# Will this change to a Trainium2 kernel pass its check?

The kernel runs 3 model parts in a row (pythia1b, helium, granmoe) on the 8 cores of one Trainium2 chip. It is written with Tile and Bass and kept as a source tree under src/, which a build step joins into one file. The check builds it, runs it in the instruction-level simulator with the race detector on, and compares the outputs with a reference. The source before the change passes.

## The change

~~~diff
--- a/src/helium/down.py
+++ b/src/helium/down.py
@@ -39,4 +39,5 @@
                 finish(k, s, e, nc.scalar, made.bank(e), made.out(e), done, aside)
     s.frees(done, *p.w_down, *p.hid)
     made.close()
+    return aside
 
--- a/src/pythia1b/fold.py
+++ b/src/pythia1b/fold.py
@@ -23,6 +23,7 @@
     k.mark["acc"] = there
     s.frees(done, recv)
     s.frees(there, out, acc, p.bias, p.xct)
+    return there
 def early(k, s, t):
     p = k.py
     recv, out = p.recv[EARLY][t], p.own[EARLY][t]
--- a/src/pythia1b/plan.py
+++ b/src/pythia1b/plan.py
@@ -48,8 +48,8 @@
         self.y = [a("late", 6144 + 3072 * j, f"y{j}", [P, 8, HALF], BF, (0, 9)) for j in range(2)]
         self.own = [[a("small", 6144 + 768 * (1 - h) + 384 * j, f"own{h}{j}", shape, BF, (5, 11)) for j in range(2)] for h, shape in enumerate(([P, 2, Q], [P, HALF]))]
         self.seen = a("const", 1824, "seen", [1, 16], BF, (0, 1))
-        self.acc = [a("early", 29824, "acc0", [P, 4, HALF], F32, (10, 10)), a("early", 56320, "acc1", [P, 4, HALF], F32, (6, 6))]
-        self.first_rows = a("small", 384, "first_rows", [Q, 1, 256], BF, (10, 11))
+        self.acc = [a("early", 29824, "acc0", [P, 4, HALF], F32, (9, 10)), a("early", 56320, "acc1", [P, 4, HALF], F32, (6, 6))]
+        self.first_rows = a("small", 384, "first_rows", [Q, 1, 256], BF, (9, 11))
         self.rows = [a("mlp", 20480, "rows01", [Q, 8, 256], BF, (10, 11)), a("small", 8448, "rows1", [Q, 2, 1, 256], BF, (6, 11))]
         self.all_first_rows = k.nc.dram_tensor("all_first_rows", [Q, 8, 256], BF)
         self.late_rows = k.nc.dram_tensor("late_rows", [Q, 2, 8, 256], BF)
--- a/src/schedule.py
+++ b/src/schedule.py
@@ -108,29 +108,30 @@
         def odd_rows():
             gains.extend(helium_norm.gains(k, s, 1))
             totals.append(helium_norm.squares(k, s, 1, totals[0]))
-        between = {4: lambda _: early_tile(k, s, 0),
-                   5: lambda _: early_tile(k, s, 1),
-                   6: lambda _: early_tile(k, s, 2),
-                   7: lambda _: (odd_rows(), early_tile(k, s, 3)),
-                   9: lambda _: totals.append(helium_norm.root(k, s, totals[1])),
+        between = {4: lambda _: (early_tile(k, s, 0), early_tile(k, s, 1)),
+                   5: lambda _: early_tile(k, s, 2),
+                   6: lambda _: (early_tile(k, s, 3), early_tile(k, s, 4)),
+                   7: lambda _: (odd_rows(), early_tile(k, s, 5)),
+                   8: lambda _: early_tile(k, s, 6),
+                   9: lambda _: (totals.append(helium_norm.root(k, s, totals[1])), early_tile(k, s, 7)),
                    10: lambda _: rows.turn(k, s, p.own[LATE], (0, 1), p.rows[LATE], p.rows[LATE][:, :, 0]),
-                   11: lambda mark: (output.zeros(k, s, mark), early_tile(k, s, 4)),
-                   12: lambda _: early_tile(k, s, 5)}
+                   11: lambda mark: output.zeros(k, s, mark)}
         made = gate.products(k, s, gains, between)
         gate.finish(k, s, made, totals[2])
         nc.scalar.preload_act_table(ACT.Sqrt)
+    k.x.scatter_parts(p.recv[EARLY][0][:], p.part[EARLY][0][:])
     rows.send(k, p.late_rows, p.rows[LATE])
     with Section(k) as s:
-        down.early(k, s, 0, range(6, 8))
-    k.x.scatter_parts(p.recv[EARLY][0][:], p.part[EARLY][0][:])
-    with Section(k) as s:
         down.early(k, s, 1, range(4))
-        helium_down.grid(k, s)
+        folded = fold.early_on_dve(k, s, 0)
+        wait(nc.sync, helium_down.grid(k, s))
+        rows.turn_half(k, s, p.own[EARLY][0], p.first_rows, nc.scalar, folded)
     k.x.scatter_parts(k.he.recv24[:], k.he.part24[:])
+    rows.send_half(k, p.all_first_rows, p.first_rows)
+    rows.store(k, [ENG.SP], rows.both(nc.sync, [p.rows[LATE]], p.late_rows, k.outs[0][192:384, :]))
     with Section(k) as s:
         helium_down.tiles(k, s, (8, 10), (nc.scalar,))
         turned = keys.pairs(k, s, range(6))
-        fold.early_on_dve(k, s, 0)
         helium_down.tiles(k, s, (12, 14), (nc.scalar,))
         turned += keys.pairs(k, s, range(6, 12))
         helium_down.tiles(k, s, (9,))
@@ -156,7 +157,6 @@
     scalar = k.nc.scalar
     granmoe_project.seen(k)
     with Section(k) as s:
-        rows.turn_half(k, s, p.own[EARLY][0], p.first_rows, scalar)
         down.early(k, s, 1, (4,))
         h, squared = granmoe_norm.rows(k, s)
         wait(k.nc.sync, h)
@@ -167,9 +167,9 @@
         new, marks = granmoe_project.turn(k, s, there)
         folded = helium_fold.tile_on_dve(k, s, 0)
         down.early(k, s, 1, (7,))
-    rows.send_half(k, p.all_first_rows, p.first_rows)
     k.x.scatter_parts(p.recv[EARLY][1][:], p.part[EARLY][1][:])
-    rows.store(k, [ENG.SP], rows.both(k.nc.sync, [p.rows[LATE]], p.late_rows, out[0][192:384, :]))
+    rows.store(k, [ENG.SP], [(k.nc.sync, p.first_rows[:, 0], out[0][0:96, 0:256]),
+                            (k.nc.sync, p.all_first_rows[:, 1:8].rearrange("p r f -> p (r f)"), out[0][0:96, 256:])])
     with Section(k) as s:
         powers = granmoe_scores.emit(k, s, turned, *marks)
         rows.turn(k, s, he.own, (0,), he.rows[0], he.rows[0][:, :, 0], folded, engine=scalar)
@@ -188,8 +188,6 @@
         output.project(k, s, there)
     rows.send(k, he.all_rows[:, :, :, 128:256], he.rows[1])
     output.send(k)
-    rows.store(k, [ENG.SP], [(k.nc.sync, p.first_rows[:, 0], out[0][0:96, 0:256]),
-                            (k.nc.sync, p.all_first_rows[:, 1:8].rearrange("p r f -> p (r f)"), out[0][0:96, 256:])])
     with Section(k) as s:
         folded = fold.early(k, s, 1)
         warm.fill(k, s, 5)
~~~

## Review

The diff moves the scatter of p.part[EARLY][0], early tiles, the fold and the first_rows send within src/schedule.py. What order do the sections around these hunks have?

~~~text
$ cat -n src/schedule.py | sed -n '60,139p'
60	        project.turn_values(k, s)
61	        for one in rest:
62	            scores.divide(k, s, *one)
63	        late.steps(2)
64	        mix.turn(k, s, LATE)
65	        late.steps(2)
66	        mix.values(k, s, LATE)
67	        late.steps(1)
68	        mix.turn(k, s, EARLY)
69	        late.steps(1)
70	        mix.values(k, s, EARLY)
71	        late.finish()
72	        s.frees(k.mark["scores"], p.q, p.k)
73	    with Section(k) as s:
74	        tables.residual(k, s)
75	        rotation.spread(k, s)
76	    rotation.emit(k)
77	    with Section(k) as s:
78	        down.grid(k, s, LATE, EVEN)
79	    k.x.scatter_parts(p.recv[LATE][0][:], p.part[LATE][0][:])
80	    with Section(k) as s:
81	        down.tiles(k, s, LATE, ODD)
82	    k.x.scatter_parts(p.recv[LATE][1][:], p.part[LATE][1][:])
83	def late_exchange(k):
84	    p = k.py
85	    with Section(k) as s:
86	        first = up.product(k, s, EARLY, 0)
87	        fold.late(k, s, 0)
88	        up.finish(k, s, EARLY, 0, *first)
89	        up.tiles(k, s, EARLY, (1, 2, 3))
90	        fold.late(k, s, 1)
91	    for j in range(2):
92	        k.x.gather_tiles(p.y[j][:], p.own[LATE][j][:])
93	def helium(k):
94	    nc, p = k.nc, k.py
95	    with Section(k) as s:
96	        more = [(k, s, EARLY, f, *up.product(k, s, EARLY, f)) for f in range(4, 8)]
97	        done, gains = more[-1][-1], []
98	        for which, rest in ((range(0, 2), more[:3]), (range(2, 4), more[3:]), (range(4, 8), [])):
99	            gains += helium_norm.gains(k, s, 0, which)
100	            for one in rest:
101	                up.finish(*one)
102	        odd_weights(k, s, gains[0], done)
103	        nc.scalar.preload_act_table(ACT.Sqrt)
104	        wait(nc.scalar, done)
105	        totals = [helium_norm.squares(k, s, 0)]
106	        keys.pad(k, s)
107	        k.stream.run(s, granmoe_load.cache(k, "k", 6) + granmoe_load.projections(k) + granmoe_load.cache(k, "v", 6))
108	        def odd_rows():
109	            gains.extend(helium_norm.gains(k, s, 1))
110	            totals.append(helium_norm.squares(k, s, 1, totals[0]))
111	        between = {4: lambda _: early_tile(k, s, 0),
112	                   5: lambda _: early_tile(k, s, 1),
113	                   6: lambda _: early_tile(k, s, 2),
114	                   7: lambda _: (odd_rows(), early_tile(k, s, 3)),
115	                   9: lambda _: totals.append(helium_norm.root(k, s, totals[1])),
116	                   10: lambda _: rows.turn(k, s, p.own[LATE], (0, 1), p.rows[LATE], p.rows[LATE][:, :, 0]),
117	                   11: lambda mark: (output.zeros(k, s, mark), early_tile(k, s, 4)),
118	                   12: lambda _: early_tile(k, s, 5)}
119	        made = gate.products(k, s, gains, between)
120	        gate.finish(k, s, made, totals[2])
121	        nc.scalar.preload_act_table(ACT.Sqrt)
122	    rows.send(k, p.late_rows, p.rows[LATE])
123	    with Section(k) as s:
124	        down.early(k, s, 0, range(6, 8))
125	    k.x.scatter_parts(p.recv[EARLY][0][:], p.part[EARLY][0][:])
126	    with Section(k) as s:
127	        down.early(k, s, 1, range(4))
128	        helium_down.grid(k, s)
129	    k.x.scatter_parts(k.he.recv24[:], k.he.part24[:])
130	    with Section(k) as s:
131	        helium_down.tiles(k, s, (8, 10), (nc.scalar,))
132	        turned = keys.pairs(k, s, range(6))
133	        fold.early_on_dve(k, s, 0)
134	        helium_down.tiles(k, s, (12, 14), (nc.scalar,))
135	        turned += keys.pairs(k, s, range(6, 12))
136	        helium_down.tiles(k, s, (9,))
137	        helium_fold.last_rows(k, s)
138	    k.x.send(k.gr.y1[:], k.he.own24[:], repeat="R p t -> S p R t")
139	    k.x.scatter_parts(k.he.recv[0][:], k.he.part[0][:])
~~~

Lines 111 to 137 showed the old section order, and that early tiles 6 and 7 had a section of their own; early_tile itself was not shown. What memory, with what stage lifetimes, do src/pythia1b/plan.py lines near the acc0 and first_rows changes lay out?

~~~text
$ cat -n src/pythia1b/plan.py | sed -n '1,75p'
1	from src.common.names import BF, F32, P
2	from src.pythia1b.config import FF_TILES, HALF, K, Q, ROWS
3	class Plan:
4	    def __init__(self, k):
5	        a = k.arena.place
6	        self.w_k = a("early", 0, "w_k", [P, K, 256], BF, (0, 2))
7	        self.w_q = a("early", 8192, "w_q", [P, K, 256], BF, (0, 2))
8	        self.w_v = a("early", 16384, "w_v", [P, K, 256], BF, (0, 2))
9	        self.x = [a("early", 24576 + 4096 * i, f"x{i}", [P, 2048], BF, (0, 1)) for i in range(3)]
10	        self.xt = a("early", 36864, "xt", [P, K, ROWS], BF, (1, 2))
11	        self.ha = a("early", 49152, "ha", [P, K, ROWS + 2], BF, (1, 2))
12	        self.hm = a("hm", 0, "hm", [P, K, ROWS + 2], BF, (1, 6))
13	        self.w_o = a("mlp", 0, "w_o", [P, 2, 2048], BF, (0, 10))
14	        self.w_up = [a("mlp", 8192 * (1 + i), f"w_up{i}", [P, 4, 1024], BF, (0, 6)) for i in range(4)]
15	        self.w_down = [a("mlp", 8192 * (5 + i), f"w_down{i}", [P, 2, 2048], BF, (0, 10)) for i in range(4)]
16	        self.stats = a("att", 14208, "stats", [P, 2, 4, 6], F32, (1, 2))
17	        self.sums = a("att", 14400, "sums", [P, 2], F32, (1, 2))
18	        self.junk = a("att", 5376, "junk", [P, 2048], BF, (1, 1))
19	        self.mv = a("att", 14496, "mv", [P, 2, 3], F32, (1, 2))
20	        self.var = a("att", 14528, "var", [P, 2, 2], F32, (1, 2))
21	        self.split = a("att", 14560, "split", [P, 2, 2, 3], BF, (1, 2))
22	        self.mean = a("part", 6144, "mean_bc", [P, ROWS], F32, (2, 8))
23	        self.root = a("part", 7680, "root_bc", [P, ROWS], F32, (2, 8))
24	        self.tmp = [a("part", 9216 + 1536 * i, f"tmp{i}", [P, ROWS], F32, (2, 2)) for i in range(2)]
25	        self.pre = [a("part", 9216 + 768 * i, f"pre{i}", [P, HALF], F32, (3, 8)) for i in range(4)]
26	        self.folded = a("const", 1632, "folded", [P, 14, 2], F32, (2, 6))
27	        self.up_bias = a("const", 1760, "up_bias", [P, FF_TILES, 2], F32, (2, 6))
28	        self.soft = a("const", 1536, "soft", [Q, 4, 4], F32, (3, 4))
29	        self.bias = a("const", 1600, "bias_od", [P, 2], F32, (0, 11))
30	        self.xc = a("att", 2304, "xc", [P, 3, 256], BF, (1, 6))
31	        self.angle_rows = a("att", 1536, "angle_rows", [Q, 2, P], BF, (0, 1))
32	        self.angles = a("part", 2048, "angles", [Q, 4, 4, 32], BF, (0, 2))
33	        self.xct = a("att", 0, "xct", [P, 2, ROWS], BF, (0, 11))
34	        self.cos = a("att", 3840, "cos", [64, ROWS], BF, (0, 2))
35	        self.sin = a("att", 4608, "sin", [64, ROWS], BF, (0, 2))
36	        self.k = a("att", 5376, "k", [P, 2, ROWS], BF, (2, 4))
37	        self.q = a("att", 6912, "q", [P, 2, ROWS], BF, (2, 4))
38	        self.v = a("att", 8448, "v", [P, 3, 256], BF, (2, 4))
39	        self.vt = a("part", 0, "vt", [P, 2, ROWS], BF, (2, 4))
40	        self.turn = a("att", 9984, "turn", [64, 2, ROWS], F32, (2, 2))
41	        self.p = [a("att", 9984 + 768 * i, f"p{i}", [Q, ROWS], BF, (3, 4)) for i in range(4)]
42	        self.pt = [a("att", 3840, "pt_early", [P, 2, HALF], BF, (4, 4)), a("att", 13056, "pt_late", [P, 3, HALF], BF, (4, 4))]
43	        self.mix = [a("att", 1536, "mix_early", [P, 2, HALF], BF, (4, 10)), a("att", 4608, "mix_late", [P, 2, HALF], BF, (4, 5))]
44	        self.hid = [[a("hid", 3072 * (1 - h) + 384 * f, f"hid{h}{f}", [P, HALF], BF, (4, 5) if h else (6, 10)) for f in range(FF_TILES)] for h in range(2)]
45	        self.part = [[a("part", at + 3072 * j, f"part{h}{j}", [P, 8, HALF], BF, life) for j in range(2)] for h, (at, life) in enumerate(((6144, (8.5, 11)), (0, (5, 6))))]
46	        self.recv = [None, [a("late", 3072 * j, f"recv1{j}", [P, 8, HALF], BF, (0, 6)) for j in range(2)]]
47	        self.recv[0] = [a(*at, f"recv0{j}", [P, 8, HALF], BF, life) for j, (at, life) in enumerate(((("att", 2304), (7, 11)), (("late", 6144), (10, 11))))]
48	        self.y = [a("late", 6144 + 3072 * j, f"y{j}", [P, 8, HALF], BF, (0, 9)) for j in range(2)]
49	        self.own = [[a("small", 6144 + 768 * (1 - h) + 384 * j, f"own{h}{j}", shape, BF, (5, 11)) for j in range(2)] for h, shape in enumerate(([P, 2, Q], [P, HALF]))]
50	        self.seen = a("const", 1824, "seen", [1, 16], BF, (0, 1))
51	        self.acc = [a("early", 29824, "acc0", [P, 4, HALF], F32, (10, 10)), a("early", 56320, "acc1", [P, 4, HALF], F32, (6, 6))]
52	        self.first_rows = a("small", 384, "first_rows", [Q, 1, 256], BF, (10, 11))
53	        self.rows = [a("mlp", 20480, "rows01", [Q, 8, 256], BF, (10, 11)), a("small", 8448, "rows1", [Q, 2, 1, 256], BF, (6, 11))]
54	        self.all_first_rows = k.nc.dram_tensor("all_first_rows", [Q, 8, 256], BF)
55	        self.late_rows = k.nc.dram_tensor("late_rows", [Q, 2, 8, 256], BF)
~~~

The diff of src/schedule.py moves the scatter into p.recv[EARLY][0] and, in later hunks, the first_rows stores across sections. What do the helper early_tile, the sections after line 139 and the final stores look like?

~~~text
$ cat -n src/schedule.py | sed -n '140,215p'
140	    with Section(k) as s:
141	        helium_down.tiles(k, s, range(11, 16, 2))
142	    k.x.scatter_parts(k.he.recv[1][:], k.he.part[1][:])
143	    return turned
144	def early_tile(k, s, j):
145	    wait(k.nc.tensor, k.mark["hid", EARLY, 7])
146	    down.early(k, s, 0, (j,))
147	def odd_weights(k, s, here, up_done):
148	    wait(k.nc.sync, here)
149	    marks = k.stream.run(s, helium_load.gate_up(k, 1))
150	    for half in range(2):
151	        k.mark["weights", 8 + 4 * half] = marks[2 * half:2 * half + 2]
152	    wait(k.nc.sync, up_done)
153	    k.stream.run(s, helium_load.down(k) + granmoe_load.output(k))
154	def granmoe(k, turned):
155	    p, he, out = k.py, k.he, k.outs
156	    scalar = k.nc.scalar
157	    granmoe_project.seen(k)
158	    with Section(k) as s:
159	        rows.turn_half(k, s, p.own[EARLY][0], p.first_rows, scalar)
160	        down.early(k, s, 1, (4,))
161	        h, squared = granmoe_norm.rows(k, s)
162	        wait(k.nc.sync, h)
163	        down.early(k, s, 1, (5,))
164	        root = granmoe_norm.root(k, s, squared)
165	        there = granmoe_project.emit(k, s, h, root)
166	        down.early(k, s, 1, (6,))
167	        new, marks = granmoe_project.turn(k, s, there)
168	        folded = helium_fold.tile_on_dve(k, s, 0)
169	        down.early(k, s, 1, (7,))
170	    rows.send_half(k, p.all_first_rows, p.first_rows)
171	    k.x.scatter_parts(p.recv[EARLY][1][:], p.part[EARLY][1][:])
172	    rows.store(k, [ENG.SP], rows.both(k.nc.sync, [p.rows[LATE]], p.late_rows, out[0][192:384, :]))
173	    with Section(k) as s:
174	        powers = granmoe_scores.emit(k, s, turned, *marks)
175	        rows.turn(k, s, he.own, (0,), he.rows[0], he.rows[0][:, :, 0], folded, engine=scalar)
176	    rows.send(k, he.all_rows[:, :, :, 0:128], he.rows[0])
177	    with Section(k) as s:
178	        product = helium_fold.product(k, s, 1)
179	        warm.fill(k, s, 8)
180	        there = granmoe_scores.divide(k, s, powers)
181	        folded = helium_fold.finish(k, s, 1, *product)
182	        there = granmoe_mix.turn(k, s, there)
183	        wait(k.nc.sync, there)
184	        rows.turn(k, s, he.own, (1,), he.rows[1], he.rows[1][:, :, 0], folded, engine=scalar)
185	        warm.fill(k, s, 3)
186	        there = granmoe_mix.values(k, s, [*there, new])
187	        warm.fill(k, s, 5)
188	        output.project(k, s, there)
189	    rows.send(k, he.all_rows[:, :, :, 128:256], he.rows[1])
190	    output.send(k)
191	    rows.store(k, [ENG.SP], [(k.nc.sync, p.first_rows[:, 0], out[0][0:96, 0:256]),
192	                            (k.nc.sync, p.all_first_rows[:, 1:8].rearrange("p r f -> p (r f)"), out[0][0:96, 256:])])
193	    with Section(k) as s:
194	        folded = fold.early(k, s, 1)
195	        warm.fill(k, s, 5)
196	        rows.turn_half(k, s, p.own[EARLY][1], p.rows[EARLY], k.nc.vector, folded)
197	    rows.send_half(k, p.rows[EARLY], p.rows[EARLY])
198	def ends(k):
199	    p, gr, he, outs = k.py, k.gr, k.he, k.outs
200	    with Section(k) as s:
201	        warm.fill(k, s, 30)
202	        output.finish(k, s)
203	    k.nc.scalar.dma_start(out=outs[2][:, :], in_=gr.rows[:])
204	    seen(k, *(t[:] for t in (gr.keys, gr.v, gr.w_q, gr.w_kv, gr.w_o, gr.angle_row, k.vectors[1].rows, *p.recv[EARLY], *he.recv, he.recv24, gr.y1)), p.all_first_rows[:, :, :])
205	    rows.store(k, [ENG.SP], [*rows.both(k.nc.sync, he.rows, he.all_rows, outs[1]),
206	                            (k.nc.sync, p.rows[EARLY][:].rearrange("p r f -> p (r f)"), outs[0][96:192, :])])
207	    seen(k, *(t[:] for t in (k.vectors[0].rows, *p.x, p.y[1], gr.recv, p.rows[EARLY], gr.rows)), *(t[:, :, :, :] for t in (p.late_rows, he.all_rows)))
208	def seen(k, *landed):
209	    sync = k.nc.sync
210	    sync.keepalive_nop([sync.lower_ap(ap) for ap in landed])
~~~

Lines 123 to 197 of src/schedule.py showed early_tile, the old sections and both store positions. Hazards from the diff: acc0 and first_rows lifetimes, the earlier scatter while part00 is unread or recv00 overwrites, the exchange counts behind rows.send, send_half and store, and DVE or SP order. What do the row functions count and wait for?

~~~text
$ cat -n src/common/rows.py | sed -n '1,70p'
1	from src.common import evacuate, transpose
2	from src.common.names import P
3	Q = 96
4	def turn_half(k, s, own, rows, engine, *marks):
5	    bank = k.banks.next(s)
6	    done = transpose.into(k, bank, [(bank.b[0:Q, P * j:P * (j + 1)], own[:, j]) for j in range(2)], P, *marks)
7	    s.frees(evacuate.copy(k, engine, bank, done, rows[:, 0], bank.b[0:Q, 0:2 * P]), rows)
8	    s.frees(done, own)
9	def send_half(k, dst, src):
10	    k.x.send_home([dst[:, :, :]], lambda r: [(dst[:, r], src[:, 0])])
11	def turn(k, s, own, which, rows, out, *marks, engine=None):
12	    nc, n = k.nc, len(which)
13	    bank = k.banks.next(s)
14	    pairs = [(bank.b[0:Q, P * (n * t + i):P * (n * t + i + 1)], own[j][:, Q * t:Q * (t + 1)]) for t in range(2) for i, j in enumerate(which)]
15	    done = transpose.into(k, bank, pairs, P, *marks)
16	    src = bank.b[0:Q, 0:2 * P * n].rearrange("p (t f) -> p t f", t=2)
17	    there = evacuate.copy(k, engine or nc.vector, bank, done, out, src)
18	    s.frees(done, *(own[j] for j in which))
19	    s.frees(there, rows)
20	def send(k, dst, src):
21	    k.x.send_home([dst[:, :, :, :]], lambda r: [(dst[:, t, r, :], src[:, t, 0, :]) for t in range(2)])
22	def store(k, engines, stores):
23	    for _ in k.x.at_home(*engines):
24	        for queue, rows, out in stores:
25	            if len(rows.shape) == 3 and len(out.shape) == 2:
26	                out = out.rearrange("(t p) n -> p t n", p=Q)
27	            queue.dma_start(out=out, in_=rows)
28	def both(queue, own, rows, out):
29	    n = own[0].shape[-1]
30	    mine = [(queue, t[:, :, 0], out[:, n * i:n * (i + 1)]) for i, t in enumerate(own)]
31	    return [*mine, (queue, rows[:, :, 1:8].rearrange("p t r f -> p t (r f)"), out[:, n * len(own):])]
~~~

The schedule calls k.x.scatter_parts, k.x.send and k.x.gather_tiles, whose definitions were not shown. Where are they and the Section class defined, and where does the arena's place method lie?

~~~text
$ grep -rnE 'def (scatter_parts|send|send_half|gather_tiles|place|frees|wait|store|turn_half|turn|early_on_dve|__enter__|__exit__)\b|^class |k\.x = ' src
src/schedule.py:23:        k.x = Exchange(k, [t[:] for t in targets] + [t[:, :, :, :] for t in (k.py.late_rows, k.he.all_rows)] + [k.py.all_first_rows[:, :, :]], 18)
src/common/arena.py:15:class Arena:
src/common/arena.py:28:    def place(self, region, at, name, shape, dtype, phases):
src/common/banks.py:2:class Bank:
src/common/banks.py:8:class Banks:
src/common/stream.py:3:class Stream:
src/common/order.py:1:class Count:
src/common/order.py:19:def wait(engine, *marks):
src/common/order.py:25:class Section:
src/common/order.py:28:    def __enter__(self):
src/common/order.py:37:    def frees(self, mark, *tensors):
src/common/order.py:43:    def __exit__(self, *exc):
src/common/setup.py:5:def place(k):
src/common/rows.py:4:def turn_half(k, s, own, rows, engine, *marks):
src/common/rows.py:9:def send_half(k, dst, src):
src/common/rows.py:11:def turn(k, s, own, which, rows, out, *marks, engine=None):
src/common/rows.py:20:def send(k, dst, src):
src/common/rows.py:22:def store(k, engines, stores):
src/common/vectors.py:6:class Vectors:
src/common/vectors.py:23:    def turn(self, s, landed=None):
src/common/matmul.py:10:class Grid:
src/common/exchange.py:6:class Exchange:
src/common/exchange.py:14:    def send(self, dst, src, **pattern):
src/common/exchange.py:19:    def scatter_parts(self, dst, src):
src/common/exchange.py:21:    def gather_tiles(self, dst, src):
src/common/kernel.py:6:class Kernel:
src/pythia1b/mix.py:4:def turn(k, s, half):
src/pythia1b/norm.py:18:def turn(k, s, i, h, reader):
src/pythia1b/plan.py:3:class Plan:
src/pythia1b/fold.py:17:def early_on_dve(k, s, t):
src/pythia1b/up.py:12:class Late:
src/pythia1b/rotary.py:8:def turn(k, s, t, there, swap, angles):
src/granmoe/mix.py:5:def turn(k, s, there):
src/granmoe/output.py:21:def send(k):
src/granmoe/project.py:19:def turn(k, s, there):
src/granmoe/plan.py:3:class Plan:
src/build.py:43:class Module:
src/build.py:181:    def place(name):
src/helium/plan.py:3:class Plan:
~~~

The grep placed Exchange in src/common/exchange.py, and src/common/rows.py lines 9 to 27 showed that send and store pass through send_home and at_home. What do those count?

~~~text
$ cat -n src/common/exchange.py | sed -n '1,70p'
1	from concourse import bass
2	from concourse.replica_groups import get_cc_xor_peer_info
3	from src.common.names import CORES, ENG
4	ALL = [list(range(CORES))]
5	ARMS = 128
6	class Exchange:
7	    def __init__(self, k, targets, slots):
8	        self.k = k
9	        self.guard = k.tc.collective(replica_groups=ALL, shared_outs=targets, sems=slots)
10	        self.cc = self.guard.__enter__()
11	        self.slot = 0
12	    def close(self):
13	        self.guard.__exit__(None, None, None)
14	    def send(self, dst, src, **pattern):
15	        sem = self.cc.sems[self.slot]
16	        self.slot += 1
17	        inc = self.cc.remote_dma_broadcast_einops(dst, src, remote_sem=sem, **pattern)
18	        self.cc.wait_inc(sem, inc, acquire=[dst])
19	    def scatter_parts(self, dst, src):
20	        self.send(dst, src, rearrange="R p S t -> S p R t")
21	    def gather_tiles(self, dst, src):
22	        self.send(dst, src, repeat="R p t -> S p R t")
23	    def send_home(self, whole, pairs):
24	        sem = self.cc.sems[self.slot]
25	        self.slot += 1
26	        for arm in self.k.tc.SwitchCoreId([ENG.Pool], n=ARMS):
27	            rank = arm.logical % CORES
28	            if rank:
29	                peer = get_cc_xor_peer_info(arm.logical, rank)
30	                to = dict(rid=peer.peer_routing_id, pnc=peer.peer_pid, write_sem=sem.sem)
31	                pieces = [([bass.Src(src)], [bass.Dst(dst, **to)]) for dst, src in pairs(rank)]
32	                self.cc.remote_dma_fused([bass.RemoteDMATransfer(dma_engine_mask=peer.peer_dma_mask, pieces=pieces)])
33	            else:
34	                masks = (get_cc_xor_peer_info(arm.logical + r, r).peer_dma_mask for r in range(1, CORES))
35	                self.cc.wait_inc(sem, sum(mask.bit_count() for mask in masks), acquire=whole)
36	    def at_home(self, *engines):
37	        for arm in self.k.tc.SwitchCoreId(engines, n=ARMS):
38	            if arm.logical % CORES == 0:
39	                yield
~~~

The grep placed Count, wait and Section in src/common/order.py. What do a Section's exit, frees and wait emit?

~~~text
$ cat -n src/common/order.py | sed -n '1,70p'
1	class Count:
2	    def __init__(self, tc, name):
3	        self.name, self.sem = name, tc.alloc_semaphore(name)
4	        self.n = 0
5	        self.entry = 0
6	        self.seen = {}
7	    def up(self, inst, after=None, by=1):
8	        if after is not None and after[1] > after[0].entry:
9	            inst.wait_op(after[0].sem, after[1] - after[0].entry, "sem-ge")
10	        inst.then_inc(self.sem, by)
11	        self.n += by
12	        return self, self.n
13	def flat(marks):
14	    for mark in marks:
15	        if isinstance(mark, list):
16	            yield from flat(mark)
17	        elif mark is not None:
18	            yield mark
19	def wait(engine, *marks):
20	    for mark in flat(marks):
21	        count, value = mark
22	        if value > count.entry and value > count.seen.get(engine, 0):
23	            engine.wait_ge(count.sem, value - count.entry)
24	            count.seen[engine] = value
25	class Section:
26	    def __init__(self, k):
27	        self.k, self.done, self.last, self.constants = k, {}, {}, {}
28	    def __enter__(self):
29	        for count in self.k.counts:
30	            count.entry = count.n
31	            count.seen = {}
32	        self.guard = self.k.tc.tile_critical(done=self.done)
33	        self.guard.__enter__()
34	        self.banks = {}
35	        self.k.section = self
36	        return self
37	    def frees(self, mark, *tensors):
38	        count, value = mark
39	        assert value > count.entry, "a mark from before this section"
40	        for t in tensors:
41	            before = self.last.get((t.name, count.name))
42	            self.last[t.name, count.name] = (count, max(value, before[1] if before else 0), t)
43	    def __exit__(self, *exc):
44	        if exc[0] is None:
45	            for bank in self.banks.values():
46	                for mark in flat([bank.free]):
47	                    if mark[1] > mark[0].entry:
48	                        self.frees(mark, bank.tensor)
49	            for count, value, t in self.last.values():
50	                self.done.setdefault((count.sem, value - count.entry), []).append(t[:])
51	            for count in self.k.counts:
52	                if count.n > count.entry:
53	                    self.done.setdefault((count.sem, count.n - count.entry), [])
54	            if self.done:
55	                self.done[next(iter(self.done))].extend(t[:] for t in self.constants.values())
56	            self.k.section = None
57	        return self.guard.__exit__(*exc)
~~~

Exchange slots advance per emission and each send owns its semaphore; src/common/order.py showed marks local to a section. src/pythia1b/plan.py puts acc0 at early 29824, now from phase 9, and first_rows at small 384. Who else lies in those two regions, and in which phases?

~~~text
$ grep -rnE '"(early|small)", ?[0-9(]' src
src/pythia1b/plan.py:6:        self.w_k = a("early", 0, "w_k", [P, K, 256], BF, (0, 2))
src/pythia1b/plan.py:7:        self.w_q = a("early", 8192, "w_q", [P, K, 256], BF, (0, 2))
src/pythia1b/plan.py:8:        self.w_v = a("early", 16384, "w_v", [P, K, 256], BF, (0, 2))
src/pythia1b/plan.py:9:        self.x = [a("early", 24576 + 4096 * i, f"x{i}", [P, 2048], BF, (0, 1)) for i in range(3)]
src/pythia1b/plan.py:10:        self.xt = a("early", 36864, "xt", [P, K, ROWS], BF, (1, 2))
src/pythia1b/plan.py:11:        self.ha = a("early", 49152, "ha", [P, K, ROWS + 2], BF, (1, 2))
src/pythia1b/plan.py:49:        self.own = [[a("small", 6144 + 768 * (1 - h) + 384 * j, f"own{h}{j}", shape, BF, (5, 11)) for j in range(2)] for h, shape in enumerate(([P, 2, Q], [P, HALF]))]
src/pythia1b/plan.py:51:        self.acc = [a("early", 29824, "acc0", [P, 4, HALF], F32, (10, 10)), a("early", 56320, "acc1", [P, 4, HALF], F32, (6, 6))]
src/pythia1b/plan.py:52:        self.first_rows = a("small", 384, "first_rows", [Q, 1, 256], BF, (10, 11))
src/pythia1b/plan.py:53:        self.rows = [a("mlp", 20480, "rows01", [Q, 8, 256], BF, (10, 11)), a("small", 8448, "rows1", [Q, 2, 1, 256], BF, (6, 11))]
src/granmoe/plan.py:9:        self.sel = a("small", 9472, "g_sel", [P, 2, P], BF, (0, 6))
src/granmoe/plan.py:10:        self.swp = a("small", 9984, "g_swp", [P, 2, P], BF, (0, 6))
src/granmoe/plan.py:16:        self.kt = a("early", 0, "g_kt", [P, PAIRS, KEYS], BF, (9, 10))
src/granmoe/plan.py:17:        self.y1 = a("small", 0, "g_y1", [P, K, ROWS], BF, (0, 11))
src/granmoe/plan.py:18:        self.sq = a("early", 14720, "g_sq", [P, K, ROWS], BF, (10, 10))
src/granmoe/plan.py:19:        self.h = a("early", 15104, "g_h", [P, K, ROWS], BF, (10, 10))
src/granmoe/plan.py:20:        self.root = a("early", 15488, "g_root", [P, ROWS], F32, (10, 10))
src/granmoe/plan.py:21:        self.qkv = a("early", 15584, "g_qkv", [P, 2, ROWS], BF, (10, 10))
src/granmoe/plan.py:22:        self.qb = a("early", 15680, "g_qb", [P, PAIRS * 52], BF, (8.5, 10))
src/granmoe/plan.py:23:        self.vn = a("early", 21152, "g_vn", [ROWS, P], BF, (8.5, 10))
src/granmoe/plan.py:24:        self.p = a("early", 21440, "g_p", [48, KEYS], BF, (10, 10))
src/granmoe/plan.py:25:        self.fresh = a("early", 17728, "g_fresh", [ROWS, 48], BF, (10, 10))
src/granmoe/plan.py:26:        self.pt = a("early", 20672, "g_pt", [P, RUN, 48], BF, (8.5, 10))
src/granmoe/plan.py:27:        self.mix = a("early", 18016, "g_mix", [P, 2, ROWS], BF, (10, 10))
src/granmoe/plan.py:28:        self.y2 = a("early", 18112, "g_y2", [P, K, ROWS], BF, (11, 11))
src/granmoe/plan.py:29:        self.rows = a("early", 18496, "g_rows", [ROWS, 1024], BF, (11, 11))
src/granmoe/plan.py:30:        self.soft = a("early", 20544, "g_soft", [48, 4], F32, (10, 10))
src/granmoe/plan.py:31:        self.diagonal = a("early", 20576, "g_diagonal", [48, 48], BF, (10, 10))
src/granmoe/plan.py:32:        self.recv = a("small", 3072, "g_recv", [P, 8, 192], BF, (0, 11))
src/helium/plan.py:6:        self.w_gate = [a("early", 28160 * j, f"w_gate{j}", [P, 8, UNITS], BF, (3, 8)) for j in range(2)]
src/helium/plan.py:7:        self.w_up = [a("early", 28160 * j + 14080, f"h_w_up{j}", [P, 8, UNITS], BF, (3, 8)) for j in range(2)]
src/helium/plan.py:10:        self.g = [a("early", 56320 + 768 * i, f"g{i}", [P, ROWS], F32, (8, 8)) for i in range(2)]
src/helium/plan.py:11:        self.u = [a("early", 57856 + 768 * i, f"u{i}", [P, ROWS], F32, (8, 8)) for i in range(2)]
src/helium/plan.py:12:        self.root = a("early", 59392, "root", [P, ROWS], F32, (8, 8))
src/helium/plan.py:15:        self.sums = a("small", 11008, "h_sums", [P, ROWS], BF, (8, 8))
src/helium/plan.py:22:        self.recv24 = a("small", 11392, "h_recv24", [P, 8, n], BF, (0, 11))
src/helium/plan.py:24:        self.own = [a("small", 7680 + 384 * j, f"h_own{j}", [P, ROWS], BF, (10, 11)) for j in range(2)]
~~~

The first hunk makes grid in src/helium/down.py return aside, and the new wait on SP uses it before the turn. What is aside, and which engine raises it?

~~~text
$ cat -n src/helium/down.py | sed -n '1,60p'
1	from src.common import evacuate, matmul
2	from src.common.names import ALU, P
3	from src.common.order import wait
4	from src.helium.config import FF, LAST, ROWS
5	ONE_BY_ONE = 3
6	def operands(k, d):
7	    p = k.he
8	    return [(p.w_down[f // 2][0:n, f % 2, d * P:(d + 1) * P], p.hid[f][0:n]) for f, n in enumerate(FF)]
9	def last_rows(k, s, d, src, done):
10	    p, row = k.he, k.py.y[d % 2]
11	    wait(k.nc.vector, done)
12	    there = k.dve.up(k.nc.vector.scalar_tensor_tensor(out=p.part24[:, d, :], in0=row[:, d // 2, LAST], scalar=0.125, in1=src[:, LAST], op0=ALU.mult, op1=ALU.add))
13	    s.frees(there, p.part24, row)
14	    return there
15	def finish(k, s, d, engine, bank, src, *marks):
16	    part = k.he.part[d % 2]
17	    s.frees(evacuate.copy(k, engine, bank, list(marks), part[:, d // 2, :], src), part)
18	def tiles(k, s, which, engines=None):
19	    p, engines = k.he, engines or (k.nc.vector, k.nc.scalar)
20	    for i, d in enumerate(which):
21	        bank = k.banks.next(s)
22	        done = matmul.group(k, bank, bank.f[:, 0:ROWS], operands(k, d))
23	        finish(k, s, d, engines[i % len(engines)], bank, bank.f[:, 0:ROWS], done)
24	    s.frees(done, *p.w_down, *p.hid)
25	    return done
26	def grid(k, s):
27	    p, nc, made = k.he, k.nc, matmul.Grid(k, s, 8, ROWS)
28	    pairs, n, left = [operands(k, d) for d in range(8)], len(FF), []
29	    for c in range(n - ONE_BY_ONE):
30	        for d, both in enumerate(pairs):
31	            made.add(d, *both[c])
32	    for d, both in enumerate(pairs):
33	        for c in range(n - ONE_BY_ONE, n):
34	            inst = made.add(d, *both[c], c == n - 1)
35	        if d % 2:
36	            done = k.pe.up(inst)
37	            aside = [last_rows(k, s, e, made.out(e), done) for e in (d - 1, d)][1]
38	            for e in (d - 1, d):
39	                finish(k, s, e, nc.scalar, made.bank(e), made.out(e), done, aside)
40	    s.frees(done, *p.w_down, *p.hid)
41	    made.close()
~~~

The change gives early_on_dve a return value in src/pythia1b/fold.py and runs it beside the grid. Which engines does it use, and on which marks?

~~~text
$ cat -n src/pythia1b/fold.py | sed -n '1,50p'
1	from src.common import evacuate, fold
2	from src.common.names import ALU
3	from src.common.order import wait
4	from src.pythia1b.config import EARLY, LATE, Q, columns
5	def sums_on_dve(k, acc, recv):
6	    wait(k.nc.vector, k.mark.get("acc"))
7	    done, m = fold.parts_on_dve(k, acc, recv)
8	    return done, k.dve.up(k.nc.vector.tensor_tensor(out=acc[:, 0, :], in0=acc[:, 0, :], in1=acc[:, 1, :], op=ALU.add), after=m)
9	def late(k, s, j):
10	    nc, p = k.nc, k.py
11	    recv, out, acc = p.recv[LATE][j], p.own[LATE][j], p.acc[LATE]
12	    done, m = sums_on_dve(k, acc, recv)
13	    there = k.dve.up(nc.vector.scalar_tensor_tensor(out=out[:], in0=acc[:, 0, :], scalar=p.bias[:, j:j + 1], in1=p.xct[:, j, columns(LATE)], op0=ALU.add, op1=ALU.add), after=m)
14	    k.mark["acc"] = there
15	    s.frees(done, recv)
16	    s.frees(there, out, acc, p.bias, p.xct)
17	def early_on_dve(k, s, t):
18	    nc, p = k.nc, k.py
19	    recv, out, acc = p.recv[EARLY][t], p.own[EARLY][t], p.acc[EARLY]
20	    done, m = sums_on_dve(k, acc, recv)
21	    for j in range(2):
22	        there = k.dve.up(nc.vector.scalar_tensor_tensor(out=out[:, j], in0=acc[:, 0, Q * j:Q * (j + 1)], scalar=p.bias[:, j:j + 1], in1=p.xct[:, j, Q * t:Q * (t + 1)], op0=ALU.add, op1=ALU.add), after=m)
23	    k.mark["acc"] = there
24	    s.frees(done, recv)
25	    s.frees(there, out, acc, p.bias, p.xct)
26	def early(k, s, t):
27	    p = k.py
28	    recv, out = p.recv[EARLY][t], p.own[EARLY][t]
29	    for j in range(2):
30	        bank, rows = k.banks.next(s), slice(Q * j, Q * (j + 1))
31	        done = fold.parts(k, bank, bank.f[:, 0:Q], [recv[:, r, rows] for r in range(8)])
32	        there = evacuate.add_tensor(k, bank, done, out[:, j], bank.f[:, 0:Q], p.xct[:, j, Q * t:Q * (t + 1)], p.bias[:, j:j + 1])
33	    s.frees(done, recv)
34	    s.frees(there, out, p.bias, p.xct)
35	    return there
~~~

The printed phase-9 tiles of early besides acc0 (g_kt, g_qb, g_vn, g_pt) all start below acc0's 29824, and their far ends were not computed; aside is the DVE mark of last_rows. early_tile 6 and 7 now write part00's last slots, part 8448 to 9216, inside the gate section. Which tiles of region part live until phase 8, and how is between consumed?

~~~text
$ grep -rnE '"part"|between|def early\(|part\[EARLY\]|tile_critical|"(small|early)", [^0-9]|a\(\*' src
src/schedule.py:111:        between = {4: lambda _: early_tile(k, s, 0),
src/schedule.py:119:        made = gate.products(k, s, gains, between)
src/schedule.py:125:    k.x.scatter_parts(p.recv[EARLY][0][:], p.part[EARLY][0][:])
src/schedule.py:171:    k.x.scatter_parts(p.recv[EARLY][1][:], p.part[EARLY][1][:])
src/common/arena.py:12:    "part": 12288,
src/common/order.py:32:        self.guard = self.k.tc.tile_critical(done=self.done)
src/common/setup.py:13:def early(k):
src/common/vectors.py:13:        self.rows = place("part" if self.quad else "const", 0 if self.quad else at, "rows_" + set_name, shape, BF, (0, 1))
src/pythia1b/down.py:23:def early(k, s, t, which):
src/pythia1b/down.py:24:    nc, part = k.nc, k.py.part[EARLY][t]
src/pythia1b/plan.py:22:        self.mean = a("part", 6144, "mean_bc", [P, ROWS], F32, (2, 8))
src/pythia1b/plan.py:23:        self.root = a("part", 7680, "root_bc", [P, ROWS], F32, (2, 8))
src/pythia1b/plan.py:24:        self.tmp = [a("part", 9216 + 1536 * i, f"tmp{i}", [P, ROWS], F32, (2, 2)) for i in range(2)]
src/pythia1b/plan.py:25:        self.pre = [a("part", 9216 + 768 * i, f"pre{i}", [P, HALF], F32, (3, 8)) for i in range(4)]
src/pythia1b/plan.py:32:        self.angles = a("part", 2048, "angles", [Q, 4, 4, 32], BF, (0, 2))
src/pythia1b/plan.py:39:        self.vt = a("part", 0, "vt", [P, 2, ROWS], BF, (2, 4))
src/pythia1b/plan.py:45:        self.part = [[a("part", at + 3072 * j, f"part{h}{j}", [P, 8, HALF], BF, life) for j in range(2)] for h, (at, life) in enumerate(((6144, (8.5, 11)), (0, (5, 6))))]
src/pythia1b/plan.py:47:        self.recv[0] = [a(*at, f"recv0{j}", [P, 8, HALF], BF, life) for j, (at, life) in enumerate(((("att", 2304), (7, 11)), (("late", 6144), (10, 11))))]
src/pythia1b/fold.py:26:def early(k, s, t):
src/helium/gate.py:12:def products(k, s, gains, between):
src/helium/gate.py:16:        if i in between:
src/helium/gate.py:17:            between[i](k.pe.up(inst))
src/helium/gate.py:21:    if K - LAST in between:
src/helium/gate.py:22:        between[K - LAST](k.pe.up(inst))
src/helium/plan.py:14:        self.acc = [a("small", at, f"h_acc{i}", [P, 2, ROWS], F32, (8, 8)) for i, at in enumerate((9472, 1408))]
src/helium/plan.py:16:        self.h = [a("part", 3072 * j, f"h{j}", [P, 8, ROWS], BF, (8, 8)) for j in range(2)]
src/helium/plan.py:18:        self.part = [a("part", 3072 * j, f"h_part{j}", [P, 8, ROWS], BF, (9, 10)) for j in range(2)]
~~~

Region part holds h1 at 3072 and part00 at 6144; root_bc's use ends before early_tile through mark hid 7. The grep gave src/helium/gate.py lines 12 to 22 as users of between. Are keys 8 and 9 called?

~~~text
$ cat -n src/helium/gate.py | sed -n '1,80p'
1	from src.common import matmul
2	from src.common.names import ACT, ALU, P
3	from src.common.order import wait
4	from src.helium.config import FF, K, ROWS
5	LAST = 4
6	def step(k, made, f, i):
7	    p, n = k.he, FF[f]
8	    j, r = divmod(i, 8)
9	    for h, w in enumerate((p.w_gate, p.w_up)):
10	        inst = made.add(2 * f + h, w[j][:, r, P * f:P * f + n], p.h[j][:, r, :], i == K - 1)
11	    return inst
12	def products(k, s, gains, between):
13	    nc, p = k.nc, k.he
14	    made = matmul.Grid(k, s, 2 * len(FF), ROWS)
15	    for i in range(K - LAST):
16	        if i in between:
17	            between[i](k.pe.up(inst))
18	        wait(nc.tensor, gains[i], k.mark.get(("weights", i)))
19	        for f in range(len(FF)):
20	            inst = step(k, made, f, i)
21	    if K - LAST in between:
22	        between[K - LAST](k.pe.up(inst))
23	    wait(nc.tensor, *gains[K - LAST:], k.mark["weights", K - LAST])
24	    marks = []
25	    for f in range(len(FF)):
26	        for i in range(K - LAST, K):
27	            inst = step(k, made, f, i)
28	        marks.append(k.pe.up(inst))
29	    s.frees(marks[-1], *p.w_gate, *p.w_up, *p.h)
30	    made.close()
31	    return list(zip(made.banks, marks))
32	def scale(k, f, bank, done, root):
33	    nc, p, n = k.nc, k.he, FF[f]
34	    g, u = p.g[f % 2], p.u[f % 2]
35	    wait(nc.vector, done, root, k.mark.get(("g", f % 2)))
36	    m = k.dve.up(nc.vector.tensor_tensor(out=g[0:n], in0=bank.f[0:n, 0:ROWS], in1=p.root[0:n], op=ALU.mult))
37	    wait(nc.scalar, m)
38	    b = k.act.up(nc.scalar.activation(out=g[0:n], in_=g[0:n], func=ACT.Silu))
39	    bank.free = k.dve.up(nc.vector.tensor_tensor(out=u[0:n], in0=bank.f[0:n, ROWS:2 * ROWS], in1=p.root[0:n], op=ALU.mult))
40	    return b, bank.free
41	def multiply(k, s, f, *marks):
42	    nc, p, n = k.nc, k.he, FF[f]
43	    g, u = p.g[f % 2], p.u[f % 2]
44	    wait(nc.vector, *marks)
45	    there = k.dve.up(nc.vector.tensor_tensor(out=p.hid[f][0:n], in0=g[0:n], in1=u[0:n], op=ALU.mult))
46	    k.mark["g", f % 2] = there
47	    s.frees(there, p.hid[f], g, u, p.root)
48	def finish(k, s, made, root):
49	    before = None
50	    for f, (bank, done) in enumerate(made):
51	        marks = scale(k, f, bank, done, root)
52	        if before:
53	            multiply(k, s, *before)
54	        before = (f, *marks)
55	    multiply(k, s, *before)
~~~

src/helium/gate.py lines 15 to 22 call key 8 and key 9 inside the loop and 12 after it, provided K is 16 as eight-row halves suggest, so likely no tile is dropped. Bank rotation, down.early's body, and the arena's overlap test were not read and stay open. Does the changed kernel build and match the reference?

## Verdict

1. The change computes early tiles 0 to 7 inside the gate section, scatters part00 before the late rows, folds beside helium_down.grid, and sends and stores first_rows sooner. 2. Missing tile: gate.py 15-22 call each key below K - LAST and that key itself; all eight tiles are still listed. 3. Memory: part00 starts at part 6144, over mean_bc and root_bc; early_tile waits for hid 7 (schedule.py 145). h1 starts at 3072. first_rows takes small 384 to 896, after g_y1's start and before h_acc1 at 1408. acc0 lies in w_gate1, whose frees are in the gate section (gate.py 29); the g_ tiles' far ends were not computed. 4. Peer writes: recv00 overwrites att 2304; peers scatter after the gate, which likely needs every core's y, gathered after fold.late (schedule.py 85-92), so likely after the old readers. 5. Marks: early_on_dve returns its last DVE mark, which turn_half passes to the transpose in the same section; aside is likewise local. 6. Counts: each send takes its own slot (exchange.py 15-18, 24-25), so reordering mixes none. The stores read late_rows and all_first_rows after their acquires. In send_home the arms of nonzero rank send and the arm of rank 0 calls wait_inc (exchange.py 26-35); no cycle appears. 7. Open: banks.py, pythia1b/down.py's body and the arena's check, unread. The heaviest risk is bank reuse beside the two grids; it likely holds, because early tiles already ran inside the gate grid.

Forecast: passes.

## The check

~~~text
tile_stack_pythia1b_helium_granmoe.py: 49 modules, 1694 lines
Relative error of output 0 in the simulator: 3.685e-03
Relative error of output 1 in the simulator: 4.500e-03
Relative error of output 2 in the simulator: 4.597e-03
1 passed
~~~

## What the pass rests on

The kernel passed, with relative errors below 4.6e-03 on all three outputs. Lines 126 and 128 of the new src/schedule.py make the folded mark and give it to the turn, and bank reuse was left open. Which bank does next hand out?

~~~text
$ cat -n src/common/banks.py | sed -n '1,50p'
1	from src.common.names import BF, F32, P
2	class Bank:
3	    def __init__(self, nc, i):
4	        self.tensor = nc.alloc_psum_tensor(f"bank{i}", [P, 512], F32)
5	        self.f = self.tensor[:]
6	        self.b = self.tensor[:].bitcast(BF)
7	        self.free = None
8	class Banks:
9	    def __init__(self, nc):
10	        self.ring = [Bank(nc, i) for i in range(8)]
11	    def next(self, section):
12	        bank = self.ring.pop(0)
13	        self.ring.append(bank)
14	        section.banks[bank.tensor.name] = bank
15	        return bank
16	    def hold(self, section, n):
17	        held = [self.next(section) for _ in range(n)]
18	        self.ring = [bank for bank in self.ring if bank not in held]
19	        return held
20	    def release(self, held):
21	        self.ring = self.ring + held
~~~

The kernel passed, and turn_half hands its marks to transpose.into with the bank (src/common/rows.py line 6). Does transpose.into wait on the bank's free mark as well as the marks, and does another wait cover the fold?

~~~text
$ cat -n src/common/transpose.py | sed -n '1,40p'
1	from src.common.order import wait
2	def into(k, bank, pairs, rows, *marks):
3	    nc = k.nc
4	    wait(nc.tensor, bank.free, *marks)
5	    for out, in_ in pairs:
6	        inst = nc.tensor.transpose(out, in_, k.use(k.ident)[0:rows, 0:rows])
7	    return k.pe.up(inst)
~~~

down.early runs before the fold and grid in the changed section, and its evacuation engines were left open (src/pythia1b/down.py line 23). Which engines and banks does it use for four tiles?

~~~text
$ cat -n src/pythia1b/down.py | sed -n '1,50p'
1	from src.common import evacuate, matmul
2	from src.common.names import P
3	from src.common.order import wait
4	from src.pythia1b.config import EARLY, FF_TILES, HALF, HEAD_TILES, Q
5	LAST = 2
6	def operands(k, half, d, rows=slice(0, HALF)):
7	    p = k.py
8	    cols = slice(d * P, (d + 1) * P)
9	    pairs = [(p.w_o[:, m, cols], p.mix[half][:, m, rows]) for m in range(HEAD_TILES)]
10	    return pairs + [(p.w_down[f // 2][:, f % 2, cols], p.hid[half][f][:, rows]) for f in range(FF_TILES)]
11	def used(k, s, half, done):
12	    p = k.py
13	    s.frees(done, p.w_o, *p.w_down, p.mix[half], *p.hid[half])
14	def tiles(k, s, half, which):
15	    nc, p = k.nc, k.py
16	    for d in which:
17	        bank = k.banks.next(s)
18	        done = matmul.group(k, bank, bank.f[:, 0:HALF], operands(k, half, d))
19	        there = evacuate.copy(k, nc.scalar, bank, done, p.part[half][d % 2][:, d // 2, :], bank.f[:, 0:HALF])
20	        s.frees(there, p.part[half][d % 2])
21	    used(k, s, half, done)
22	    return done
23	def early(k, s, t, which):
24	    nc, part = k.nc, k.py.part[EARLY][t]
25	    for r in which:
26	        bank = k.banks.next(s)
27	        wait(nc.tensor, bank.free)
28	        for j in range(2):
29	            pairs = operands(k, EARLY, 2 * r + j, slice(Q * t, Q * (t + 1)))
30	            for i, (left, right) in enumerate(pairs):
31	                inst = nc.tensor.matmul(bank.f[:, Q * j:Q * (j + 1)], lhsT=left, rhs=right, start=i + j == 0, stop=i == len(pairs) - 1, skip_group_check=True)
32	        done = k.pe.up(inst)
33	        s.frees(evacuate.copy(k, nc.scalar, bank, done, part[:, r, :], bank.f[:, 0:HALF]), part)
34	    used(k, s, EARLY, done)
35	def grid(k, s, half, which):
36	    nc, p = k.nc, k.py
37	    made = matmul.Grid(k, s, len(which), HALF)
38	    pairs = [operands(k, half, d) for d in which]
39	    n = len(pairs[0])
40	    for c in range(n - LAST):
41	        for i, both in enumerate(pairs):
42	            made.add(i, *both[c])
43	    for i, both in enumerate(pairs):
44	        for c in range(n - LAST, n):
45	            inst = made.add(i, *both[c], c == n - 1)
46	        if i % 2:
47	            done, r = k.pe.up(inst), which[i - 1] // 2
48	            out, src = p.part[half][which[i] % 2][:, r:r + 2, :], made.bank(i).f[:, 0:2 * HALF].rearrange("p (i t) -> p i t", i=2)
49	            s.frees(evacuate.copy(k, nc.scalar if i // 2 % 2 else nc.vector, made.bank(i), done, out, src), p.part[half][which[i] % 2])
50	    used(k, s, half, done)
~~~

helium_down.grid builds matmul.Grid with 8 outputs, and Grid is defined in src/common/matmul.py from line 10. How many banks does it take, and when does it wait for them?

~~~text
$ cat -n src/common/matmul.py | sed -n '1,45p'
1	from src.common.names import P
2	from src.common.order import wait
3	def group(k, bank, out, pairs, *marks):
4	    nc = k.nc
5	    wait(nc.tensor, bank.free, *marks)
6	    last = len(pairs) - 1
7	    for i, (left, right) in enumerate(pairs):
8	        inst = nc.tensor.matmul(out, lhsT=left, rhs=right, start=i == 0, stop=i == last)
9	    return k.pe.up(inst)
10	class Grid:
11	    def __init__(self, k, s, count, cols, per=2):
12	        self.k, self.count, self.cols, self.per = k, count, cols, per
13	        self.banks = k.banks.hold(s, -(-count // per))
14	        self.empty = list(self.banks)
15	    def bank(self, i):
16	        return self.banks[i // self.per]
17	    def out(self, i, n=P):
18	        at = self.cols * (i % self.per)
19	        return self.bank(i).f[0:n, at:at + self.cols]
20	    def add(self, i, left, right, last=False):
21	        bank, nc = self.bank(i), self.k.nc
22	        start = bank in self.empty
23	        if start:
24	            self.empty.remove(bank)
25	            wait(nc.tensor, bank.free)
26	        return nc.tensor.matmul(self.out(i, left.shape[-1]), lhsT=left, rhs=right, start=start, stop=last, skip_group_check=True)
27	    def close(self):
28	        self.k.banks.release(self.banks)
~~~

After four early tiles take banks and the grid holds four of eight, close restores the ring, so turn_half takes the first early tile's bank, freed by ACT (banks.py 11 to 21, pythia1b/down.py 26 to 33). Its free mark does not cover the DVE fold. Does the check fail without the folded mark?

The folded mark makes PE wait for DVE's last write of p.own[EARLY][0] before the transposes that read it. The change moved both into one section, so a section boundary no longer orders them. The bank's free mark comes from ACT's copy of an early tile, and the grid's matmuls wait for no mark of this section's DVE. Without folded, no read line orders the DVE writes of own00 before the PE reads, and the race detector should report them.

~~~diff
--- a/src/schedule.py
+++ b/src/schedule.py
@@ -125,7 +125,7 @@
         down.early(k, s, 1, range(4))
         folded = fold.early_on_dve(k, s, 0)
         wait(nc.sync, helium_down.grid(k, s))
-        rows.turn_half(k, s, p.own[EARLY][0], p.first_rows, nc.scalar, folded)
+        rows.turn_half(k, s, p.own[EARLY][0], p.first_rows, nc.scalar)
     k.x.scatter_parts(k.he.recv24[:], k.he.part24[:])
     rows.send_half(k, p.all_first_rows, p.first_rows)
     rows.store(k, [ENG.SP], rows.both(nc.sync, [p.rows[LATE]], p.late_rows, k.outs[0][192:384, :]))
~~~

Data race: the race detector should raise RaceCondition on own00, between the DVE scalar_tensor_tensor of early_on_dve and the PE transpose of turn_half, in the section with helium_down.grid.

~~~text
tile_stack_pythia1b_helium_granmoe.py: 49 modules, 1694 lines
E   concourse.bass_interp.WorkerRaceCondition: Worker process crashed during simulation: 1 (exit code 1), 2 (exit code 1), 3 (exit code 1), 4 (exit code 1), 5 (exit code 1), 6 (exit code 1), 7 (exit code 1), 8 (exit code 1)
E   Worker 1 raised bass_rust.RaceCondition: Single-core race (core 0)
E   WRITE(timed_kernel/own00_184) without proper synchronization with prior op READ(timed_kernel/own00_184) which is PE instruction #1204, but this WRITE is only synchronized with PE instructions through #1067.
E   Prior Instruction I-2548 :  PE Matmult wait:S[act]>=79 out=[dt.bfloat16@bank4_set:[[1024, 96], [1, 128]]] in=[dt.bfloat16@timed_kernel/ident_94_set:[[128, 128], [1, 128]], dt.bfloat16@timed_kernel/own00_184_set:[[192, 128], [1, 96]]] start_tensor_calc=True stop_tensor_calc=True is_transpose=True tile_size=(128, 128) tile_position=(0, 0)  layer=timed_kernel
E   Current Instruction I-2460 : DVE TensorScalarPtr wait:S[dve]>=194 out=[dt.bfloat16@timed_kernel/own00_184_set:[[192, 128], [1, 96]]] in=[dt.float32@timed_kernel/acc0_189_set:[[768, 128], [1, 96]], dt.float32@timed_kernel/bias_od_138_set:[[2, 128], [1, 1]], dt.bfloat16@timed_kernel/xct_142_set:[[768, 128], [1, 96]]] op0=AluOpType.add reverse0=False op1=AluOpType.add reverse1=False apply_transpose=False is_tensor_scalar_addr=False is_scalar_tensor_tensor=True is_tensor_tensor_scan=False negate_second_output=False  update:S[dve]++1 layer=timed_kernel
E   Prior READ AP: PhysicalAccessPattern(ap=[[192, 128], [1, 96]], offset=0, dtype=dt.bfloat16, dynamic_ap_info=None, memref='timed_kernel/own00_184', memsetref='timed_kernel/own00_184_set', shape_register=None, bass_ap=None)
E   Current WRITE AP: PhysicalAccessPattern(ap=[[192, 128], [1, 96]], offset=0, dtype=dt.bfloat16, dynamic_ap_info=None, memref='timed_kernel/own00_184', memsetref='timed_kernel/own00_184_set', shape_register=None, bass_ap=None)
E   Shadow view of prior READ:1434
E   Shadow view of current WRITE:1434
E   Prior Instruction Traceback:
E     File "test_sim_stack_pythia1b_helium_granmoe.py", line 1161, in test_tile_stack_pythia1b_helium_granmoe
E       _rtest()
E     File "test_sim_stack_pythia1b_helium_granmoe.py", line 867, in test_tile_stack_pythia1b_helium_granmoe
E       _ret = tile_stack_pythia1b_helium_granmoe_kernel(tc, ins, outs)
E     File "src/main.py:15, in tile_stack_pythia1b_helium_granmoe_kernel
E       schedule__run(tc, ins, outs)
E     File "src/schedule.py:27, in schedule__run
E       schedule__granmoe(k, schedule__helium(k))
E     File "src/schedule.py:128, in schedule__helium
E       common_rows__turn_half(k, s, p.own[pythia1b_config__EARLY][0], p.first_rows, nc.scalar)
E     File "src/common/rows.py:6, in common_rows__turn_half
E       done = common_transpose__into(k, bank, [(bank.b[0:common_rows__Q, common_names__P * j:common_names__P * (j + 1)], own[:, j]) for j in range(2)], common_names__P, *marks)
E     File "src/common/transpose.py:6, in common_transpose__into
E       inst = nc.tensor.transpose(out, in_, k.use(k.ident)[0:rows, 0:rows])
E   Current Instruction Traceback:
E     File "test_sim_stack_pythia1b_helium_granmoe.py", line 1161, in test_tile_stack_pythia1b_helium_granmoe
E       _rtest()
E     File "test_sim_stack_pythia1b_helium_granmoe.py", line 867, in test_tile_stack_pythia1b_helium_granmoe
E       _ret = tile_stack_pythia1b_helium_granmoe_kernel(tc, ins, outs)
E     File "src/main.py:15, in tile_stack_pythia1b_helium_granmoe_kernel
E       schedule__run(tc, ins, outs)
E     File "src/schedule.py:27, in schedule__run
E       schedule__granmoe(k, schedule__helium(k))
E     File "src/schedule.py:126, in schedule__helium
E       folded = pythia1b_fold__early_on_dve(k, s, 0)
E     File "src/pythia1b/fold.py:22, in pythia1b_fold__early_on_dve
E       there = k.dve.up(nc.vector.scalar_tensor_tensor(out=out[:, j], in0=acc[:, 0, pythia1b_config__Q * j:pythia1b_config__Q * (j + 1)], scalar=p.bias[:, j:j + 1], in1=p.xct[:, j, pythia1b_config__Q * t:pythia1b_config__Q * (t + 1)], op0=common_names__ALU.add, op1=common_names__ALU.add), after=m)
E   caused by RuntimeError: in instruction I-2460: OpDebugInfo(OpDebugInfoData { op_name: None, tensorizer_id: None, filename: Some("tile_stack_pythia1b_helium_granmoe.py"), lineno: Some(1087), bass_funcname: Some("pythia1b_fold__early_on_dve"), kernel_name: Some("test_tile_stack_pythia1b_helium_granmoe:timed_kernel"), 
E   (The other workers' errors are in this exception's `raised`, and on stderr.)
1 failed
~~~

## Why

The changed kernel passed. In src/schedule.py, fold.early_on_dve and rows.turn_half now share a section, and the fold's returned DVE mark, folded, reaches the PE wait in src/common/transpose.py before own00 is read. Taking that mark alone away brought a RaceCondition on own00: the PE transpose, printed with a wait for act >= 79, had read the tile before the DVE write, which was not synchronized with it. The runs do not isolate the earlier scatter, the moved early tiles, the wait on SP or the longer lifetimes of acc0 and first_rows. Here own00 held with its DVE fold and PE transposes in separate sections, or in one section with the fold's mark passed to the transposes, and failed in one section without that mark.

Read before the verdict: src/schedule.py:60-139, src/pythia1b/plan.py:1-75, src/schedule.py:140-215, src/common/rows.py:1-70, src/common/exchange.py:1-70, src/common/order.py:1-70, src/helium/down.py:1-60, src/pythia1b/fold.py:1-50, src/helium/gate.py:1-80.
